# Will this change to a Trainium2 kernel pass its check?

The kernel runs 3 model parts in a row (internlm, longf, tinymoe) on the 8 cores of one Trainium2 chip. It is written with Tile and Bass and kept as a source tree under src/, which a build step joins into one file. The check builds it, runs it in the instruction-level simulator with the race detector on, and compares the outputs with a reference. The source before the change passes.

## The change

~~~diff
--- a/src/internlm/attend.py
+++ b/src/internlm/attend.py
@@ -1,5 +1,5 @@
 from src.common import softmax
-from src.internlm.config import GROUP, TILES
+from src.internlm.config import FIRST, GROUP, TILES
 def where(k, u):
     i, g = u // GROUP, u % GROUP
     if i < TILES - 1:
@@ -32,5 +32,9 @@
     softmax.mix_pe(k, u, k.bank[7][:, 0:128], [k.t.v[:, j] for j in range(i + 1)], [(k.s.ve, i + 1), (k.s.me, u)])
 def mixed_dve(k, u):
     i, g = u // GROUP, u % GROUP
-    softmax.mixed(k, u, k.bank[7][:, 0:128], k.t.mine[:, i, 128 * g : 128 * g + 128], k.nc.vector)
+    mix, mine = k.bank[7][:, 0:128], k.t.mine[:, i]
+    if i == 0:
+        softmax.mixed(k, u, mix.rearrange("e (q t) -> e q t", t=FIRST), mine.rearrange("e (q h t) -> e h q t", h=GROUP, t=FIRST)[:, g], k.nc.vector)
+    else:
+        softmax.mixed(k, u, mix, mine[:, 128 * g : 128 * g + 128], k.nc.vector)
 
--- a/src/internlm/config.py
+++ b/src/internlm/config.py
@@ -5,12 +5,11 @@
 SCALE = 0.088388348
 UNITS = TILES * GROUP
 FIRST = 32
-OWN = FIRST + 128
 RANGES = ((0, 384), (768, 640))
 BLOCKS = 8
-STEPS = ((0, 3, 0), (3, 6, 1), (6, 8, 1))
+STEPS = ((0, 3, 0), (3, 7, 1), (7, 8, 1))
 MIX0_IN, MIX1_IN = 8 * 2, 4 * 8 + 4 * 4
-MIX_OUT = 8 * 2 + 2 * 2 * 8 + 2 * 2 * 4
+MIX0_OUT, MIX1_OUT = 8 * 2, 2 * 2 * 8 + 2 * 2 * 4
 def block(ap, b):
     return ap[:, 0:384].rearrange("p (q b) -> p b q", b=3)[:, b] if b < 3 else ap[:, 128 * b : 128 * b + 128]
 def tile_of(rank):
--- a/src/internlm/deliver.py
+++ b/src/internlm/deliver.py
@@ -1,9 +1,10 @@
 from src.common.exchange import send
 from src.common.routes import CORES, EIGHT, IDS, rank, to_any
-from src.internlm.config import BLOCKS, FIRST, MIX_OUT, columns_of, tile_of
+from src.internlm.config import BLOCKS, FIRST, MIX1_OUT, columns_of, tile_of
+from src.internlm.gather import sent_first
 def pe(k):
     pe, t, s = k.nc.tensor, k.t, k.s
-    pe.wait_ge(s.ys, 4)
+    pe.wait_ge(s.ys, 3)
     pe.wait_ge(s.ge, 2)
     for src, bank, n in ((t.yT, 2, 128), (t.yT0, 3, FIRST)):
         for b in range(BLOCKS):
@@ -11,7 +12,8 @@
         last.then_inc(s.nt, 1)
 def act(k):
     a, t, s = k.nc.scalar, k.t, k.s
-    a.wait_ge(s.x1s, MIX_OUT)
+    a.wait_ge(s.x1s, MIX1_OUT)
+    sent_first(k, a)
     for n, (dst, bank, rows) in enumerate(((t.yn, 2, 128), (t.yn0, 3, FIRST))):
         a.wait_ge(s.nt, n + 1)
         src = k.bank16[bank][0:rows]
--- a/src/internlm/gather.py
+++ b/src/internlm/gather.py
@@ -1,21 +1,22 @@
 from src.common.exchange import send_all
 from src.common.routes import IDS, NEAR, order, rank
-from src.internlm.config import FIRST, GROUP, MIX_OUT, OWN, tile_of
+from src.internlm.config import FIRST, GROUP, MIX0_OUT, MIX1_OUT, tile_of
 def pool(k, i):
     g, t, s = k.nc.gpsimd, k.t, k.s
     for arm in g.switch_core_id(n=IDS):
         g.wait_ge(s.me, GROUP * (i + 1))
-        to, moves = t.mixT[:, rank(arm)], {}
-        for peer in order(rank(arm)):
-            if i == 0:
-                lo = FIRST * (tile_of(peer) - 1)
-                moves[peer] = [(to[:, h, 0:FIRST], t.mine[:, 0, 128 * h + lo : 128 * h + lo + FIRST], 0) for h in range(GROUP)]
-            elif i == tile_of(peer):
-                moves[peer] = [(to[:, h, FIRST:OWN], t.mine[:, i, 128 * h : 128 * h + 128], 0) for h in range(GROUP)]
-        if i:
-            send_all(g, arm, moves, s.x1r1, s.x1s)
-        else:
-            send_all(g, arm, moves, s.x1r0, s.x1s, NEAR, 16)
+        me = rank(arm)
+        to = t.mixT[:, me].rearrange("e h t -> e (h t)")
+        send_all(g, arm, {peer: [(to, t.mine[:, i], 0)] for peer in order(me) if i == tile_of(peer)}, s.x1r1, s.x1s)
+def first_pool(k):
+    g, t, s = k.nc.gpsimd, k.t, k.s
+    for arm in g.switch_core_id(n=IDS):
+        g.wait_ge(s.me, GROUP)
+        me = rank(arm)
+        to, mine = t.mixT0[:, me].rearrange("e h t -> e (h t)"), t.mine[:, 0].rearrange("e (q n) -> e q n", n=GROUP * FIRST)
+        send_all(g, arm, {peer: [(to, mine[:, tile_of(peer) - 1], 0)] for peer in order(me)}, s.x1r0, s.x1s0, NEAR, 8)
 def sent_pool(k):
-    k.nc.gpsimd.wait_ge(k.s.x1s, MIX_OUT)
+    k.nc.gpsimd.wait_ge(k.s.x1s, MIX1_OUT)
+def sent_first(k, engine):
+    engine.wait_ge(k.s.x1s0, MIX0_OUT)
 
--- a/src/internlm/output.py
+++ b/src/internlm/output.py
@@ -1,8 +1,10 @@
 from src.common.matmul import accumulate
-from src.internlm.config import CHUNKS, FIRST, MIX0_IN, MIX1_IN, OWN, STEPS, UNITS, block
+from src.internlm.config import BLOCKS, CHUNKS, FIRST, MIX0_IN, MIX1_IN, STEPS, UNITS, block
 def blocks(k, n):
     lo, hi, bank = STEPS[n]
-    return k.bank[bank][:, 0 : OWN * (hi - lo)].rearrange("p (b t) -> p b t", t=OWN)
+    return k.bank[bank][:, 0 : 128 * (hi - lo)].rearrange("p (b t) -> p b t", t=128)
+def first_blocks(k):
+    return k.bank[STEPS[2][2]][:, 128 : 128 + FIRST * BLOCKS].rearrange("p (b t) -> p b t", t=FIRST)
 def begin_pe(k, n):
     pe, t, s, y, (lo, hi, _) = k.nc.tensor, k.t, k.s, blocks(k, n), STEPS[n]
     if n == 0:
@@ -12,25 +14,30 @@
         k.stream.wait(pe, "wo_rest")
         pe.wait_ge(s.te, UNITS)
     else:
-        pe.wait_ge(s.ys, 3)
+        pe.wait_ge(s.ys, 2)
     for b in range(lo, hi):
-        pe.matmul(y[:, b - lo, 0:FIRST], block(t.xo0, b), t.ident[0:FIRST, 0:FIRST], start=b == lo, stop=False, skip_group_check=True)
-    for b in range(lo, hi):
-        pe.matmul(y[:, b - lo, FIRST:OWN], block(t.xo, b), t.ident, start=False, stop=False, skip_group_check=True)
+        pe.matmul(y[:, b - lo], block(t.xo, b), t.ident, start=b == lo, stop=False, skip_group_check=True)
     if n == 0:
-        pe.wait_ge(s.x1r0, MIX0_IN)
         pe.wait_ge(s.x1r1, MIX1_IN)
 def block_pe(k, n, b, first=0, end=CHUNKS):
     t, (lo, hi, _) = k.t, STEPS[n]
     pairs = ((block(t.wo[:, c], b), t.mixT[:, c // 2, c % 2]) for c in range(first, end))
     last = accumulate(k.nc.tensor, blocks(k, n)[:, b - lo], pairs, new=False, done=end == CHUNKS)
-    if b == hi - 1 and end == CHUNKS:
+    if n < 2 and b == hi - 1 and end == CHUNKS:
         last.then_inc(k.s.oo, 1)
+def first_pe(k):
+    pe, t, y = k.nc.tensor, k.t, first_blocks(k)
+    for b in range(BLOCKS):
+        pe.matmul(y[:, b], block(t.xo0, b), t.ident[0:FIRST, 0:FIRST], start=False, stop=False, skip_group_check=True)
+    pe.wait_ge(k.s.x1r0, MIX0_IN)
+    for b in range(BLOCKS):
+        last = accumulate(pe, y[:, b], ((block(t.wo[:, c], b), t.mixT0[:, c // 2, c % 2]) for c in range(CHUNKS)), new=False)
+    last.then_inc(k.s.oo, 1)
 def dve(k, n):
-    dve, t, y, (lo, hi, _) = k.nc.vector, k.t, blocks(k, n), STEPS[n]
+    dve, t, (lo, hi, _) = k.nc.vector, k.t, STEPS[n]
     dve.wait_ge(k.s.oo, n + 1)
-    own = dve.tensor_copy(t.yT[:, lo:hi], y[:, :, FIRST:OWN])
-    if n == 0:
-        own.then_inc(k.s.ys, 1)
-    dve.tensor_copy(t.yT0[:, lo:hi], y[:, :, 0:FIRST]).then_inc(k.s.ys, 1)
+    last = dve.tensor_copy(t.yT[:, lo:hi], blocks(k, n))
+    if n == 2:
+        last = dve.tensor_copy(t.yT0, first_blocks(k))
+    last.then_inc(k.s.ys, 1)
 
--- a/src/internlm/plan.py
+++ b/src/internlm/plan.py
@@ -11,11 +11,11 @@
     "yT": (R1 + 36992, (128, 8, 128), BF), "yT0": (R1 + 39040, (128, 8, 32), BF), "yn": (R1 + 39552, (128, 1024), BF), "yn0": (R1 + 30336, (32, 1024), BF),
     "junk": (R4, (128, 2048), BF),
     "x": (A, (128, 5, 2048), BF), "wq": (A + 20480, (128, 16, 256), BF), "wk": (A + 28672, (128, 16, 128), BF), "wv": (A + 32768, (128, 16, 128), BF),
-    "wo": (B, (128, 16, 1024), BF), "mixT": (B + 32768, (128, 8, 2, 160), BF),
+    "wo": (B, (128, 16, 1024), BF), "mixT": (B + 32768, (128, 8, 2, 128), BF), "mixT0": (B + 36864, (128, 8, 2, 32), BF),
 }
 LOCAL = "idl con sq tx xe acc rp ra ve kt ke sc mx ex rc nm pt te pv me oo ys nt nv".split()
 REMOTE = ["x1r0", "x1r1", "y0r"]
-SENT = ["x1s", "y0s"]
+SENT = ["x1s", "x1s0", "y0s"]
 def load(k):
     t, ins, load = k.t, k.ins, k.stream.load
     rows = lambda i: (t.x[:, i], ins["internlm_x"][128 * i : 128 * i + 128, :])
--- a/src/longf/attend.py
+++ b/src/longf/attend.py
@@ -11,7 +11,7 @@
     if u == FIRST_UNIT:
         free = [(k.s.ld, 2), (k.s.la, 2), (k.s.con, RANKED)]
     else:
-        free = {1: [], 2: [(k.s.ys, 2)]}.get(u - FIRST_UNIT, [(k.s.ex, u - 2)])
+        free = {1: [], 2: [(k.s.ys, 1)]}.get(u - FIRST_UNIT, [(k.s.ex, u - 2)])
     if u == FIRST_UNIT + HEADS:
         free = [*free, (k.s.x2h, HALO)]
     rows, b = slice(64 * (h % 2), 64 * (h % 2) + 64), h // 2
--- a/src/longf/handover.py
+++ b/src/longf/handover.py
@@ -23,6 +23,8 @@
         g.tensor_copy(t.lown, t.lx[:, l, :, :, lo : lo + 64]).then_inc(s.xl, 1)
 def out_sp(k):
     k.nc.sync.wait_ge(k.s.x2s, X_OUT)
+    k.nc.sync.wait_ge(k.s.x2r0, X_IN)
+    k.nc.sync.wait_ge(k.s.x2r1, X_IN)
 def halo_out_sp(k):
     k.nc.sync.wait_ge(k.s.x2hs, HALO)
 def sent_pool(k):
--- a/src/longf/mlp.py
+++ b/src/longf/mlp.py
@@ -50,7 +50,7 @@
     if q == 0:
         if tile == 0:
             pe.wait_ge(s.xf, 1)
-            pe.wait_ge(s.ys, 4)
+            pe.wait_ge(s.ys, 3)
             pe.wait_ge(s.gp, 3)
             k.stream.wait(pe, "bdown", "wd")
         for lo, hi in parts:
--- a/src/order/attention.py
+++ b/src/order/attention.py
@@ -11,6 +11,7 @@
     plan.load_rest(k)
     lplan.load_small(k)
     mplan.load_small(k)
+    mplan.load_pieces(k, 1, 2)
     k.here = k.nc.sync.partition_id() == 0
 def pe(k):
     warm.ones_pe(k, 8, 6)
@@ -141,7 +142,6 @@
         project.sums(k, 0, half, k.nc.gpsimd)
     for half in range(2):
         project.sums(k, 1, half, k.nc.gpsimd)
-    gather.pool(k, 0)
     for half in range(2):
         project.sums(k, 2, half, k.nc.gpsimd)
     gather.pool(k, 1)
--- a/src/order/longf.py
+++ b/src/order/longf.py
@@ -1,33 +1,34 @@
 from src.common import warm
+from src.internlm import gather
 from src.internlm import output as first
 from src.longf import attend, handover, plan, project, scatter
 from src.tinymoe import plan as mplan
 def sp(k):
     handover.out_sp(k)
-    mplan.load_pieces(k, 1, 3)
+    mplan.load_pieces(k, 2, 3)
     plan.load_output(k)
     mplan.load_pieces(k, 3, 4)
     plan.load_up(k)
 def pe(k):
     first.begin_pe(k, 1)
-    for b in (3, 4, 5):
+    for b in (3, 4, 5, 6):
         first.block_pe(k, 1, b)
-    warm.pe(k, 14, 6)
+    warm.pe(k, 10, 6)
     for n in range(2):
         project.pe(k, n)
     for u in (10, 11, 12):
         attend.scores_pe(k, u)
     first.begin_pe(k, 2)
     attend.turn_pe(k, 10)
-    first.block_pe(k, 2, 6, 0, 8)
+    first.block_pe(k, 2, 7, 0, 4)
     attend.turn_pe(k, 11)
     attend.mix_pe(k, 10)
-    first.block_pe(k, 2, 6, 8, 16)
+    first.block_pe(k, 2, 7, 4, 8)
     attend.turn_pe(k, 12)
     attend.mix_pe(k, 11)
-    first.block_pe(k, 2, 7, 0, 8)
+    first.block_pe(k, 2, 7, 8, 12)
     attend.mix_pe(k, 12)
-    first.block_pe(k, 2, 7, 8, 16)
+    first.block_pe(k, 2, 7, 12, 16)
     for u in (13, 14, 15):
         attend.scores_pe(k, u)
     attend.turn_pe(k, 13)
@@ -50,6 +51,7 @@
 def pool(k):
     handover.sent_pool(k)
     handover.halo_pool(k)
+    gather.first_pool(k)
     scatter.pool(k)
 PROGRAMS = (sp, pool, pe, act, dve)
 
--- a/src/order/mlp.py
+++ b/src/order/mlp.py
@@ -15,8 +15,8 @@
     enter.sent_sp(k)
 def pe(k):
     gates.pe(k)
+    first.first_pe(k)
     output.begin_pe(k)
-    warm.pe(k, 12, 6)
     output.pe(k)
     warm.pe(k, 3, 6)
     output.pair_pe(k)
@@ -50,9 +50,9 @@
         enter.squares_act(k)
         enter.rms_act(k)
 def dve(k):
-    first.dve(k, 2)
     gates.diagonal_dve(k)
     gates.dve(k)
+    first.dve(k, 2)
     output.dve(k)
     mlp.turned_dve(k)
     output.rest_dve(k)
~~~

## Review

The diff moves first.dve(k, 2) behind gates.diagonal_dve and gates.dve in src/order/mlp.py and puts first.first_pe behind gates.pe. This look asks what order each engine of that phase follows around the hunks, and which calls stand ahead of the moved ones.

~~~text
$ cat -n src/order/mlp.py | sed -n '1,75p'
1	from src.common import warm
2	from src.internlm import deliver
3	from src.internlm import output as first
4	from src.longf import finish, mlp, output, parts, plan, scatter
5	from src.tinymoe import enter, gates
6	from src.tinymoe import plan as mplan
7	def sp(k):
8	    scatter.out_sp(k)
9	    plan.load_down(k)
10	    mplan.load_pieces(k, 4, 5)
11	    mlp.out_sp(k)
12	    mplan.load_pieces(k, 5, 7)
13	    parts.out_sp(k)
14	    mplan.load_pieces(k, 7, 8)
15	    enter.sent_sp(k)
16	def pe(k):
17	    gates.pe(k)
18	    output.begin_pe(k)
19	    warm.pe(k, 12, 6)
20	    output.pe(k)
21	    warm.pe(k, 3, 6)
22	    output.pair_pe(k)
23	    warm.pe(k, 7, 6)
24	    mlp.turn_pe(k)
25	    warm.pe(k, 26, 6)
26	    for q in range(3):
27	        mlp.up_pe(k, q)
28	    for tile in range(2):
29	        for q in range(3):
30	            mlp.down_pe(k, tile, q)
31	    deliver.pe(k)
32	    warm.pe(k, 16, 5)
33	    finish.pe(k)
34	    for _ in enter.owners(k.nc.tensor):
35	        warm.pe(k, 8, 5)
36	        enter.pair_pe(k)
37	        warm.pe(k, 3, 5)
38	        enter.pick_pe(k)
39	        warm.pe(k, 26, 5)
40	def act(k):
41	    output.act(k)
42	    k.nc.scalar.preload_act_table_set("gelu_apprx_tanh_and_others")
43	    for q in range(3):
44	        mlp.gelu_act(k, q)
45	    k.nc.scalar.preload_act_table_set("natural_log_exp_and_others")
46	    parts.copy_act(k)
47	    deliver.act(k)
48	    finish.act(k)
49	    for _ in enter.owners(k.nc.scalar):
50	        enter.squares_act(k)
51	        enter.rms_act(k)
52	def dve(k):
53	    first.dve(k, 2)
54	    gates.diagonal_dve(k)
55	    gates.dve(k)
56	    output.dve(k)
57	    mlp.turned_dve(k)
58	    output.rest_dve(k)
59	    parts.copy_dve(k)
60	    parts.add_dve(k)
61	    finish.dve(k)
62	    for _ in enter.owners(k.nc.vector):
63	        enter.scale_dve(k)
64	        enter.picked_dve(k)
65	def pool(k):
66	    mlp.share_pool(k)
67	    parts.pool(k, 0)
68	    parts.pool(k, 1)
69	    deliver.pool(k, range(3, 8))
70	    enter.pool(k)
71	    deliver.pool(k, range(3))
72	PROGRAMS = (sp, pool, pe, act, dve)
~~~

The hunk lines show pe with gates.pe at line 17 ahead of output.begin_pe, and dve with first.dve(k, 2) at line 53 ahead of gates.diagonal_dve and gates.dve, lines 54 and 55. This look asks which banks, tiles and semaphores the gates calls use, since the moved first_pe and first.dve use bank STEPS[2][2].

~~~text
$ cat -n src/tinymoe/gates.py | sed -n '1,60p'
1	from src.common.types import ALU
2	from src.longf.config import FIRST_UNIT, UNITS
3	from src.tinymoe.config import EXPERTS, TOKENS
4	def diagonal_dve(k):
5	    dve, t, gp = k.nc.vector, k.t, k.s.gp
6	    k.stream.wait(dve, "gates")
7	    dve.wait_ge(k.s.idl, 16)
8	    dve.wait_ge(k.s.xl, 1)
9	    dve.tensor_copy(t.gtf, t.gt).then_inc(gp, 1)
10	    dve.wait_ge(gp, 1)
11	    for e in range(EXPERTS):
12	        last = dve.tensor_scalar(t.diag[:, e], t.ident[0:TOKENS, 0:TOKENS], t.gtf[:, e : e + 1], None, ALU.mult)
13	    last.then_inc(gp, 1)
14	def pe(k):
15	    pe, t, s = k.nc.tensor, k.t, k.s
16	    pe.wait_ge(s.gp, 2)
17	    pe.wait_ge(s.me, FIRST_UNIT + UNITS)
18	    pe.matmul(k.bank[7][:, 0 : EXPERTS * TOKENS], t.ones[0:TOKENS, :], t.diag.rearrange("t e u -> t (e u)"), start=True, stop=True).then_inc(s.gq, 1)
19	def dve(k):
20	    dve, t, s = k.nc.vector, k.t, k.s
21	    dve.wait_ge(s.gq, 1)
22	    dve.tensor_copy(t.gb.rearrange("p e t -> p (e t)"), k.bank[7][:, 0 : EXPERTS * TOKENS]).then_inc(s.gp, 1)
~~~

gates.py shows bank 7, t.gtf, t.diag and t.gb, with semaphores gp, gq, me and xl. From the output.py and gather.py hunks, wo, mixT0 and xo0 are now read up to first_pe, and mine up to first_pool. This look asks where these internlm tiles lie, with their bases.

~~~text
$ cat -n src/internlm/plan.py | sed -n '1,60p'
1	from src.common.arena import A, B, R1, R4
2	from src.common.routes import IDS, rank
3	from src.common.types import BF, F32
4	from src.internlm.config import CHUNKS, FIRST, TILES, columns_of, tile_of
5	PLACES = {
6	    "gain": (R1, (128, 16), BF), "cs": (R1 + 32, (128, 2, 5, 64), BF), "ssq": (R1 + 1312, (128, 8), F32), "rms": (R1 + 1344, (128, 8), F32),
7	    "lnv": (R1 + 1376, (128, 8), F32), "stat": (R1 + 1408, (128, 16, 4), F32), "rot": (R1 + 1664, (128, 2, 4, 3, 64), F32),
8	    "qk": (R1 + 7808, (128, 2, 3, 128), BF), "qkT": (R1 + 9344, (128, 3, 640), BF), "v": (R1 + 13184, (128, 5, 128), BF), "hT": (R1 + 14464, (128, 2, 16, 128), BF),
9	    "p": (R1 + 22656, (128, 2, 640), BF), "pn": (R1 + 25216, (128, 2, 640), BF), "pT": (R1 + 27776, (128, 2, 640), BF),
10	    "mine": (R1 + 30336, (128, 5, 256), BF), "xo": (R1 + 32896, (128, 1024), BF), "xo0": (R1 + 34944, (32, 1024), BF),
11	    "yT": (R1 + 36992, (128, 8, 128), BF), "yT0": (R1 + 39040, (128, 8, 32), BF), "yn": (R1 + 39552, (128, 1024), BF), "yn0": (R1 + 30336, (32, 1024), BF),
12	    "junk": (R4, (128, 2048), BF),
13	    "x": (A, (128, 5, 2048), BF), "wq": (A + 20480, (128, 16, 256), BF), "wk": (A + 28672, (128, 16, 128), BF), "wv": (A + 32768, (128, 16, 128), BF),
14	    "wo": (B, (128, 16, 1024), BF), "mixT": (B + 32768, (128, 8, 2, 160), BF),
15	}
16	LOCAL = "idl con sq tx xe acc rp ra ve kt ke sc mx ex rc nm pt te pv me oo ys nt nv".split()
17	REMOTE = ["x1r0", "x1r1", "y0r"]
18	SENT = ["x1s", "y0s"]
19	def load(k):
20	    t, ins, load = k.t, k.ins, k.stream.load
21	    rows = lambda i: (t.x[:, i], ins["internlm_x"][128 * i : 128 * i + 128, :])
22	    by_chunk = lambda n: ins["internlm_" + n].rearrange("(p c) n -> p c n", c=CHUNKS)
23	    half = lambda dst, n, h: (dst[:, 8 * h : 8 * h + 8], by_chunk(n)[:, 8 * h : 8 * h + 8])
24	    by_tile = lambda n: ins["internlm_" + n].rearrange("(i p) e -> p i e", p=128)
25	    load("x0", rows(0))
26	    load("gain", (t.gain, ins["internlm_g_a"].rearrange("(p c) -> p c", c=CHUNKS)))
27	    numbers = {w: k.stream.book(w, 2) for w in ("wk", "wv")}
28	    for h in range(2):
29	        for w in ("wk", "wv"):
30	            k.stream.start(numbers[w][h], *half(getattr(t, w), "w_" + w[1], h))
31	        if h == 0:
32	            load("x1", rows(1))
33	    load("wq", half(t.wq, "w_q", 0), half(t.wq, "w_q", 1))
34	    load("x2", rows(2))
35	    load("turn", (t.cs[:, 0], by_tile("cos")), (t.cs[:, 1], by_tile("sin")))
36	    for i in range(3, TILES):
37	        load(f"x{i}", rows(i))
38	def load_output(k):
39	    t, x, w = k.t, k.ins["internlm_x"], k.ins["internlm_w_o"].rearrange("(c p) n -> p c n", p=128)
40	    numbers = k.stream.book("xo", 4), k.stream.book("wo_first", 4)
41	    for arm in k.nc.sync.switch_core_id(n=IDS):
42	        me = rank(arm)
43	        rows = [(t.xo, 128 * tile_of(me), 128), (t.xo0, FIRST * (tile_of(me) - 1), FIRST)]
44	        own = [(dst[:, to : to + n], x[r : r + m, lo : lo + n]) for dst, r, m in rows for lo, to, n in columns_of(me)]
45	        lo, to, n = columns_of(me)[0]
46	        first = [(t.wo[:, c : c + 4, to : to + n], w[:, c : c + 4, lo : lo + n]) for c in range(0, CHUNKS, 4)]
47	        for j, part in zip((*numbers[0], *numbers[1]), (*own, *first)):
48	            k.stream.start(j, *part)
49	def load_rest(k):
50	    w, numbers = k.ins["internlm_w_o"].rearrange("(c p) n -> p c n", p=128), k.stream.book("wo_rest", 8)
51	    for arm in k.nc.sync.switch_core_id(n=IDS):
52	        lo, to, n = columns_of(rank(arm))[1]
53	        for j, (c, a) in zip(numbers, ((c, a) for c in range(0, CHUNKS, 4) for a in (0, n // 2))):
54	            k.stream.start(j, k.t.wo[:, c : c + 4, to + a : to + a + n // 2], w[:, c : c + 4, lo + a : lo + a + n // 2])
~~~

internlm/plan.py lines 10 to 14 place wo at B, mixT at B + 32768, mine and yn0 both at R1 + 30336, xo0 at R1 + 34944. The hunks lengthen the lives of wo, mine and xo0. This look asks which other places in src/ are built on the same bases, and what the bases are.

~~~text
$ grep -rnE '\((A|B|C|D|E|R[0-9]|LOW|HIGH|TOP)( [+-] [^,]*)?, \(|^[A-Z0-9, ]+ = .*[0-9]{3,}|arena' src
src/tinymoe/config.py:1:WIDTH, FEATURES, TOKENS = 1536, 512, 96
src/tinymoe/config.py:6:HALF = 384
src/tinymoe/config.py:7:SLICE = 192
src/tinymoe/plan.py:1:from src.common.arena import R1, R2, R4, SLOTS
src/tinymoe/plan.py:7:    "h": (R1 + 41600, (128, 3, 12, 32), BF), "y2": (R2 + 28288, (96, 1536), BF), "part": (R2 + 3712, (128, 12, 96), BF),
src/tinymoe/plan.py:8:    "sg": (R2 + 19072, (128, 2, 4, 96), F32), "hid3": (R2 + 12928, (128, 2, 4, 96), BF),
src/tinymoe/plan.py:9:    "got": (R4, (128, 8, 96), BF), "goth": (R4 + 1536, (64, 8, 96), BF), "gm": (R4 + 6400, (128, 12), BF), "gt": (R4 + 6432, (96, 5), BF),
src/tinymoe/plan.py:10:    "gtf": (R4 + 6464, (96, 5), F32), "gb": (R4 + 6496, (128, 5, 96), F32), "xn": (R4 + 8416, (128, 384), BF), "hown": (R4 + 9184, (64, 12, 32), BF), "hx": (R1 + 14464, (64, 3, 12, 32), BF),
src/tinymoe/plan.py:11:    "tb": (R4 + 9952, (96, 192), BF), "diag": (R2 + 3712, (96, 5, 96), BF),
src/main.py:4:from src.common import arena, consts, stream
src/main.py:33:    k.t = arena.place(nc, {**consts.PLACES, **internlm.PLACES, **longf.PLACES, **tinymoe.PLACES})
src/main.py:34:    k.bank, k.bank16, k.every = arena.banks(nc)
src/internlm/config.py:1:TOKENS, WIDTH, HEAD = 640, 2048, 128
src/internlm/config.py:5:SCALE = 0.088388348
src/internlm/config.py:8:OWN = FIRST + 128
src/internlm/config.py:9:RANGES = ((0, 384), (768, 640))
src/internlm/project.py:3:COLUMNS = {"wk": (256, 384), "wv": (384, 512), "wq": (0, 256)}
src/internlm/plan.py:1:from src.common.arena import A, B, R1, R4
src/internlm/plan.py:6:    "gain": (R1, (128, 16), BF), "cs": (R1 + 32, (128, 2, 5, 64), BF), "ssq": (R1 + 1312, (128, 8), F32), "rms": (R1 + 1344, (128, 8), F32),
src/internlm/plan.py:7:    "lnv": (R1 + 1376, (128, 8), F32), "stat": (R1 + 1408, (128, 16, 4), F32), "rot": (R1 + 1664, (128, 2, 4, 3, 64), F32),
src/internlm/plan.py:8:    "qk": (R1 + 7808, (128, 2, 3, 128), BF), "qkT": (R1 + 9344, (128, 3, 640), BF), "v": (R1 + 13184, (128, 5, 128), BF), "hT": (R1 + 14464, (128, 2, 16, 128), BF),
src/internlm/plan.py:9:    "p": (R1 + 22656, (128, 2, 640), BF), "pn": (R1 + 25216, (128, 2, 640), BF), "pT": (R1 + 27776, (128, 2, 640), BF),
src/internlm/plan.py:10:    "mine": (R1 + 30336, (128, 5, 256), BF), "xo": (R1 + 32896, (128, 1024), BF), "xo0": (R1 + 34944, (32, 1024), BF),
src/internlm/plan.py:11:    "yT": (R1 + 36992, (128, 8, 128), BF), "yT0": (R1 + 39040, (128, 8, 32), BF), "yn": (R1 + 39552, (128, 1024), BF), "yn0": (R1 + 30336, (32, 1024), BF),
src/internlm/plan.py:12:    "junk": (R4, (128, 2048), BF),
src/internlm/plan.py:13:    "x": (A, (128, 5, 2048), BF), "wq": (A + 20480, (128, 16, 256), BF), "wk": (A + 28672, (128, 16, 128), BF), "wv": (A + 32768, (128, 16, 128), BF),
src/internlm/plan.py:14:    "wo": (B, (128, 16, 1024), BF), "mixT": (B + 32768, (128, 8, 2, 160), BF),
src/common/arena.py:2:CONST = 16512
src/common/arena.py:3:R1 = CONST + 3136
src/common/arena.py:4:R2 = R1 + 43904
src/common/arena.py:5:R4 = R2 + 41504
src/common/arena.py:6:A = R4 + 10336
src/common/arena.py:7:PIECE = 12288
src/common/arena.py:9:C = B + 37888
src/common/arena.py:11:SLOTS = [A, A + PIECE, A + 2 * PIECE, R1 + 1664, *(zone + n * PIECE for zone in (B, C) for n in range(3))]
src/common/stream.py:1:RING, SHORT = 16, 1024
src/common/routes.py:4:IDS = 128
src/common/consts.py:3:from src.common.arena import CONST
src/common/consts.py:6:NEG = -float(2**100)
src/longf/config.py:1:WIDTH, HEADS, HEAD = 768, 3, 64
(54 lines in all)
~~~

The list was cut at 40 of 54 lines. It shows diag and part at R2 + 3712, hx at R1 + 14464, and arena.py line 11 with SLOTS from PIECE, A, R1 + 1664, B and C. This look asks which pieces land in which slots, and where tinymoe's loads and tiles meet wo and mixT0.

~~~text
$ cat -n src/tinymoe/plan.py | sed -n '1,60p'
1	from src.common.arena import R1, R2, R4, SLOTS
2	from src.common.stream import SHORT
3	from src.common.types import BF, F32
4	from src.internlm.config import TILES
5	from src.tinymoe.config import CHUNKS, PIECES
6	PLACES = {
7	    "h": (R1 + 41600, (128, 3, 12, 32), BF), "y2": (R2 + 28288, (96, 1536), BF), "part": (R2 + 3712, (128, 12, 96), BF),
8	    "sg": (R2 + 19072, (128, 2, 4, 96), F32), "hid3": (R2 + 12928, (128, 2, 4, 96), BF),
9	    "got": (R4, (128, 8, 96), BF), "goth": (R4 + 1536, (64, 8, 96), BF), "gm": (R4 + 6400, (128, 12), BF), "gt": (R4 + 6432, (96, 5), BF),
10	    "gtf": (R4 + 6464, (96, 5), F32), "gb": (R4 + 6496, (128, 5, 96), F32), "xn": (R4 + 8416, (128, 384), BF), "hown": (R4 + 9184, (64, 12, 32), BF), "hx": (R1 + 14464, (64, 3, 12, 32), BF),
11	    "tb": (R4 + 9952, (96, 192), BF), "diag": (R2 + 3712, (96, 5, 96), BF),
12	    **{f"piece{j}": (SLOTS[j % len(SLOTS)], (128, 4, 1536) if kind == "down" else (128, 12, 512), BF) for j, (kind, _) in enumerate(PIECES)},
13	}
14	LOCAL = "gp gq rq xs hp hw hr hs mg mu sl sb hd dw yy pd pa sm su".split()
15	REMOTE = ["x5r", "x6r", "x7r"]
16	SENT = ["x5s", "x6s", "x7s"]
17	EARLY = 8
18	def room(k, j):
19	    s = k.s
20	    if j == 0:
21	        return [(s.tx, 6), (s.sq, 9)]
22	    if j < 3:
23	        return [(s.tx, 2 * TILES), (s.sq, 3 * TILES), (s.acc, TILES)]
24	    if j == 3:
25	        return [(s.pv, 10)]
26	    if j < 7:
27	        return [(s.oo, 3)]
28	    if j < 10:
29	        return [(s.lo, 1), (s.up, 3), (s.dn, 2)][: j - 6]
30	    return [(s.mg, 1), (s.mu, 1), (s.mg, 2), (s.mu, 2), (s.dw, 1)][j - 10 : j - 9]
31	def load_small(k):
32	    k.stream.load("gates", (k.t.gt, k.ins["tinymoe_gates"][:]))
33	    k.stream.load("gm", (k.t.gm, k.ins["tinymoe_g_m"].rearrange("(p c) -> p c", c=CHUNKS)))
34	def load_pieces(k, lo, hi):
35	    for j in range(lo, hi):
36	        kind, e = PIECES[j]
37	        dst, src = getattr(k.t, f"piece{j}"), k.ins["tinymoe_w_" + kind][e]
38	        if kind == "down":
39	            src, step = src.rearrange("(f p) n -> p f n", p=128), 1
40	        else:
41	            src, step = src.rearrange("(p c) n -> p c n", c=CHUNKS), 2 if j < EARLY else 4
42	        for sem, value in room(k, j):
43	            k.nc.sync.wait_ge(sem, value)
44	        k.stream.load(f"piece{j}", *((dst[:, c : c + step], src[:, c : c + step]) for c in range(0, dst.shape[1], step)), cut=SHORT // 2 if j == 0 else SHORT if j < EARLY else None)
~~~

The same list ended before longf/plan.py, whose load_output, load_up and load_down are called in src/order/longf.py and src/order/mlp.py. This look asks where the longf tiles and weights lie, and whether any reach wo, mixT0, mine or xo0 before first_pe or first_pool.

~~~text
$ cat -n src/longf/plan.py | sed -n '1,70p'
1	from src.common.arena import C, R2
2	from src.common.stream import SHORT
3	from src.common.types import BF, F32
4	from src.longf.config import B_K, B_Q, B_V, HALF
5	PLACES = {
6	    "q": (R2, (128, 2, 256), BF), "kk": (R2 + 1024, (128, 2, 384), BF), "vv": (R2 + 2560, (128, 3, 192), BF),
7	    "lx": (R2 + 3712, (128, 2, 2, 3, 128), BF), "lown": (R2 + 8320, (128, 2, 3, 64), BF), "lmix": (R2 + 9088, (64, 3, 256), BF),
8	    "mixo": (R2 + 10624, (128, 6, 64), BF), "tmp": (R2 + 11392, (128, 384), F32), "x1": (R2 + 12928, (128, 384), F32),
9	    "x1b": (R2 + 14464, (128, 384), BF), "x1T": (R2 + 15232, (128, 3, 2, 64), BF), "xg": (R2 + 16000, (128, 4, 3, 2, 64), BF), "hid": (R2 + 19072, (128, 6, 256), BF),
10	    "part2": (R2 + 22144, (128, 2, 768), BF), "got2": (R2 + 28288, (128, 4, 384), BF), "sum2": (R2 + 31360, (128, 2, 384), F32),
11	    "y1b": (R2 + 34432, (128, 384), BF), "rows": (R2 + 35200, (128, 1536), BF), "vec": (R2 + 38272, (128, 4, 384), BF),
12	    "bn": (R2 + 41408, (128, 6), F32), "mv": (R2 + 41440, (128, 2), F32),
13	    "ln": (R2 + 41472, (128, 8), F32),
14	    "wq2": (C, (128, 6, 192), BF), "wk2": (C + 2304, (128, 6, 192), BF), "wv2": (C + 4608, (128, 6, 192), BF), "wo2": (C + 6912, (128, 6, 768), BF),
15	    "wu": (C + 16128, (128, 6, 768), BF), "wd": (C + 25344, (128, 6, 768), BF), "y1": (R2 + 22144, (128, 8, 384), BF),
16	}
17	LOCAL = "lk lq ld la xl lo st pr rs ct xb xf xt xv up ge dn dc dd zz yb".split()
18	REMOTE = ["x2r0", "x2r1", "x2h", "x3r", "x4r", "x4b", "y1c", "y1r"]
19	SENT = ["x2s", "x2hs", "x3s", "x4s", "x4bs", "y1cs", "y1s"]
20	def load_heads(k):
21	    by_chunk = lambda n: k.ins["longf_" + n].rearrange("(h p c) n -> p h c n", h=2, c=3)
22	    heads = [(dst.rearrange("p (h c) n -> p h c n", h=2), by_chunk(n)) for dst, n in ((k.t.wq2, "w_q"), (k.t.wk2, "w_k"), (k.t.wv2, "w_v"))]
23	    k.stream.load("heads", *heads)
24	    k.stream.load("biases", *((k.t.rows[64:65, at : at + 192], k.ins["longf_" + n][:].unsqueeze(0)) for at, n in ((B_V, "b_v"), (B_Q, "b_q"), (B_K, "b_k"))))
25	def load_small(k):
26	    t, ins = k.t, k.ins
27	    row = lambda n, lo, hi: ins["longf_" + n][lo:hi].unsqueeze(0)
28	    half = lambda n, h: row(n, HALF * h, HALF * h + HALF).to_broadcast([64, HALF])
29	    k.stream.load("bo", (t.rows[0:1, 768:1536], row("b_o", 0, 768)))
30	    k.stream.load("vec", *((t.vec[64 * h : 64 * h + 64, j], half(n, h)) for j, n in enumerate(("g_a", "b_a", "g_m", "b_m")) for h in range(2)))
31	    k.stream.load("bup", (t.rows[0:1, 0:768], row("b_up", 0, 768)))
32	    k.stream.load("bdown", (t.rows[32:33, 0:768], row("b_down", 0, 768)))
33	def load_rows(k, name, dst, source):
34	    src = k.ins["longf_" + source].rearrange("(c p) n -> p c n", p=128)
35	    k.stream.load(name, *((dst[:, c], src[:, c]) for c in range(6)), cut=SHORT)
36	def load_output(k):
37	    load_rows(k, "wo2", k.t.wo2, "w_o")
38	def load_up(k):
39	    load_rows(k, "wu", k.t.wu, "w_up")
40	def load_down(k):
41	    load_rows(k, "wd", k.t.wd, "w_down")
~~~

tinymoe/plan.py puts diag at R2 + 3712, where longf/plan.py line 7 puts lx; pieces 4 to 6 wait for oo 3. Hazards: diag over lx once first.dve(k, 2) stands later; counts of x1s, x1s0, x1r0; bank 1 start flags; pool and sp blocking. This look asks what dve, pe, pool and act do before the phase of the gates.

~~~text
$ cat -n src/order/longf.py | sed -n '1,60p'
1	from src.common import warm
2	from src.internlm import output as first
3	from src.longf import attend, handover, plan, project, scatter
4	from src.tinymoe import plan as mplan
5	def sp(k):
6	    handover.out_sp(k)
7	    mplan.load_pieces(k, 1, 3)
8	    plan.load_output(k)
9	    mplan.load_pieces(k, 3, 4)
10	    plan.load_up(k)
11	def pe(k):
12	    first.begin_pe(k, 1)
13	    for b in (3, 4, 5):
14	        first.block_pe(k, 1, b)
15	    warm.pe(k, 14, 6)
16	    for n in range(2):
17	        project.pe(k, n)
18	    for u in (10, 11, 12):
19	        attend.scores_pe(k, u)
20	    first.begin_pe(k, 2)
21	    attend.turn_pe(k, 10)
22	    first.block_pe(k, 2, 6, 0, 8)
23	    attend.turn_pe(k, 11)
24	    attend.mix_pe(k, 10)
25	    first.block_pe(k, 2, 6, 8, 16)
26	    attend.turn_pe(k, 12)
27	    attend.mix_pe(k, 11)
28	    first.block_pe(k, 2, 7, 0, 8)
29	    attend.mix_pe(k, 12)
30	    first.block_pe(k, 2, 7, 8, 16)
31	    for u in (13, 14, 15):
32	        attend.scores_pe(k, u)
33	    attend.turn_pe(k, 13)
34	    for u in (14, 15):
35	        attend.turn_pe(k, u)
36	        attend.mix_pe(k, u - 1)
37	    attend.mix_pe(k, 15)
38	def act(k):
39	    for n in range(2):
40	        project.act(k, n)
41	    for step, u in zip("xxtxttxxtxtt", (10, 11, 10, 12, 11, 12, 13, 14, 13, 15, 14, 15)):
42	        (attend.exp_act if step == "x" else attend.turned_act)(k, u)
43	def dve(k):
44	    first.dve(k, 1)
45	    for n in range(2):
46	        project.dve(k, n)
47	    steps = {"m": attend.max_dve, "w": attend.weigh_dve, "o": attend.mixed_dve}
48	    for step, u in zip("mmwmwowoommwmwowoo", (10, 11, 10, 12, 11, 10, 12, 11, 12, 13, 14, 13, 15, 14, 13, 15, 14, 15)):
49	        steps[step](k, u)
50	def pool(k):
51	    handover.sent_pool(k)
52	    handover.halo_pool(k)
53	    scatter.pool(k)
54	PROGRAMS = (sp, pool, pe, act, dve)
~~~

longf/plan.py and tinymoe/plan.py give lx and diag one start, R2 + 3712, with diag 960 bytes long and lx 3072. This look asks which lines of src/ touch lx or diag, or wait for or increment ld, la, xl, x2r0, x2r1 and gp.

~~~text
$ grep -rnE '\.(lx|diag|lown|ld|la|lq|xl|x2r0|x2r1|x2s|gp|gq|mixo)\b' src
src/tinymoe/gates.py:5:    dve, t, gp = k.nc.vector, k.t, k.s.gp
src/tinymoe/gates.py:8:    dve.wait_ge(k.s.xl, 1)
src/tinymoe/gates.py:12:        last = dve.tensor_scalar(t.diag[:, e], t.ident[0:TOKENS, 0:TOKENS], t.gtf[:, e : e + 1], None, ALU.mult)
src/tinymoe/gates.py:16:    pe.wait_ge(s.gp, 2)
src/tinymoe/gates.py:18:    pe.matmul(k.bank[7][:, 0 : EXPERTS * TOKENS], t.ones[0:TOKENS, :], t.diag.rearrange("t e u -> t (e u)"), start=True, stop=True).then_inc(s.gq, 1)
src/tinymoe/gates.py:21:    dve.wait_ge(s.gq, 1)
src/tinymoe/gates.py:22:    dve.tensor_copy(t.gb.rearrange("p e t -> p (e t)"), k.bank[7][:, 0 : EXPERTS * TOKENS]).then_inc(s.gp, 1)
src/longf/handover.py:11:        send_all(g, arm, {peer: [(t.lx[:, l, me % 2], t.yT[:, 0:3], 0)] for peer in order(me)[::2]}, getattr(s, f"x2r{l}"), s.x2s, NEAR)
src/longf/handover.py:15:        g.wait_ge(s.ld, 1)
src/longf/handover.py:16:        g.wait_ge(s.la, 1)
src/longf/handover.py:20:        g.wait_ge(s.x2r0, X_IN)
src/longf/handover.py:21:        g.wait_ge(s.x2r1, X_IN)
src/longf/handover.py:23:        g.tensor_copy(t.lown, t.lx[:, l, :, :, lo : lo + 64]).then_inc(s.xl, 1)
src/longf/handover.py:25:    k.nc.sync.wait_ge(k.s.x2s, X_OUT)
src/longf/handover.py:29:    k.nc.gpsimd.wait_ge(k.s.x2s, X_OUT)
src/longf/output.py:11:    pe.wait_ge(s.xl, 1)
src/longf/output.py:16:            pe.matmul(y[h].rearrange("t (q c) -> t c q", c=3)[:, c], t.lown[:, h, c], t.ident, start=False, stop=False, skip_group_check=True)
src/longf/output.py:22:            last = pe.matmul(y[h], t.mixo[:, c], t.wo2[:, c, HALF * h : HALF * h + HALF], start=False, stop=c == CHUNKS - 1, skip_group_check=True)
src/longf/mlp.py:54:            pe.wait_ge(s.gp, 3)
src/longf/project.py:18:    x = [t.lx[:, l, c // 3, c % 3] for c in range(CHUNKS)]
src/longf/project.py:25:    accumulate(pe, qacc[:, 128:320], ((x[c], t.wv2[:, c]) for c in range(CHUNKS)), new=False).then_inc(s.lq, 1)
src/longf/project.py:32:    dve.tensor_scalar(t.q[0:64, 1, here], acc[0:64, 128:256], SCALE, None, ALU.mult).then_inc(k.s.ld, 1)
src/longf/project.py:35:    a.wait_ge(k.s.lq, n + 1)
src/longf/project.py:37:    a.copy(t.vv[:, l], acc[:, 128:320]).then_inc(k.s.la, 1)
src/longf/attend.py:12:        free = [(k.s.ld, 2), (k.s.la, 2), (k.s.con, RANKED)]
src/longf/scatter.py:11:            moves[peer] = [(t.mixo[64 * (n % 2) : 64 * (n % 2) + 64, n // 2], t.lmix[:, h, lo : lo + 64], 64 * (n % 2)) for h, n in heads]
~~~

The gather hunk replaces two moves per peer by one and sends with NEAR, 8 in place of NEAR, 16, while MIX0_IN stays 8 * 2. This look asks how send_all in src/common/exchange.py turns moves into transfers and semaphore increments.

~~~text
$ cat -n src/common/exchange.py | sed -n '1,60p'
1	from concourse.bass_core_rust import Dst, RemoteDMATransfer
2	from src.common.routes import ALL, for_signal, near, rank, route, shares
3	def send(g, to, out, in_, recv, sent):
4	    pid, rid, mask = to
5	    g.remote_dma(out, in_, recv, sent, pid, rid, mask)
6	def port(partition):
7	    return partition % 32 // 4 * 2 + partition // 64
8	def dealt(moves, engines, turn, rows):
9	    visits = {}
10	    for out, in_, base in moves:
11	        for lo in range(0, out.shape[0], rows):
12	            visits.setdefault(port(base + lo), []).append((out[lo : lo + rows], in_[lo : lo + rows]))
13	    pieces = [(p, visits[p][n]) for n in range(max(map(len, visits.values()))) for p in sorted(visits) if n < len(visits[p])]
14	    for e in range(engines):
15	        mine = pieces[e::engines]
16	        first = turn * max(1, len({p for p, _ in mine}) // 4) % len(mine)
17	        yield [piece for _, piece in mine[first:] + mine[:first]]
18	def send_all(g, arm, moves, recv, sent, own=ALL, rows=4):
19	    transfers = []
20	    for close in (True, False):
21	        peers = [p for p in moves if near(arm, p) == close]
22	        for peer, engines in zip(peers, shares(own if close else route(arm, peers[0])[2], len(peers)) if peers else ()):
23	            pid, rid, _ = route(arm, peer)
24	            for engine, pieces in zip(engines, dealt(moves[peer], len(engines), rank(arm), rows)):
25	                pieces = [([in_], [Dst(out, rid=rid, pnc=pid, write_sem=recv)]) for out, in_ in pieces]
26	                transfers.append(RemoteDMATransfer(dma_engine_mask=1 << engine, pieces=pieces))
27	    g.remote_dma_fused(transfers, local_sem=sent)
28	def signal(g, arm, peer, recv, sent):
29	    pid, rid, mask = for_signal(arm, peer)
30	    g.remote_sem_update(recv, sent, pid, rid, mask)
~~~

Diag over lx: xl follows the lown copy (handover.py:23), and pe reads lx in project.pe before mixes. exchange.py sends, for each peer, one transfer per engine of that peer's share. New hazard: gates.pe's gp 2 once came after first.dve(k, 2). This look asks which banks src/longf uses and what pe waits for there.

~~~text
$ grep -rnE 'bank|every|pe\.wait_ge|dve\.wait_ge|def .*(pe|dve)\(' src/longf
src/longf/parts.py:6:def copy_dve(k):
src/longf/parts.py:23:def add_dve(k):
src/longf/parts.py:25:    dve.wait_ge(k.s.x4b, PART_IN)
src/longf/parts.py:27:    dve.wait_ge(k.s.xf, 1)
src/longf/parts.py:28:    dve.wait_ge(zz, 1)
src/longf/parts.py:30:    dve.wait_ge(zz, 2)
src/longf/output.py:5:    return [k.bank[0][64 * h : 64 * h + 64, 0:HALF] for h in range(2)]
src/longf/output.py:6:def begin_pe(k):
src/longf/output.py:9:    pe.wait_ge(s.ex, FIRST_UNIT + UNITS)
src/longf/output.py:10:    pe.wait_ge(s.con, PAIR)
src/longf/output.py:11:    pe.wait_ge(s.xl, 1)
src/longf/output.py:17:def pe(k):
src/longf/output.py:19:    pe.wait_ge(s.x3r, MIX_IN)
src/longf/output.py:24:def pair_pe(k):
src/longf/output.py:26:def dve(k):
src/longf/output.py:27:    dve, t, s, y = k.nc.vector, k.t, k.s, k.bank[0][:, 0:HALF]
src/longf/output.py:29:    dve.wait_ge(s.lo, 1)
src/longf/output.py:34:def rest_dve(k):
src/longf/mlp.py:7:def turn_pe(k):
src/longf/mlp.py:9:    pe.wait_ge(s.te, FIRST_UNIT + UNITS)
src/longf/mlp.py:10:    pe.wait_ge(s.xb, 1)
src/longf/mlp.py:12:        last = pe.transpose(k.bank16[4][:, 128 * c : 128 * c + 128], k.t.x1b[:, 128 * c : 128 * c + 128], k.t.ident)
src/longf/mlp.py:14:def turned_dve(k):
src/longf/mlp.py:16:    k.nc.vector.tensor_copy(k.t.x1T.rearrange("p c h t -> p (c h t)"), k.bank16[4][:, 0:HALF]).then_inc(k.s.xv, 1)
src/longf/mlp.py:26:def up_pe(k, q):
src/longf/mlp.py:27:    pe, t, s, acc = k.nc.tensor, k.t, k.s, k.bank[ROWS[q]]
src/longf/mlp.py:30:        pe.wait_ge(s.me, FIRST_UNIT + UNITS)
src/longf/mlp.py:36:        pe.wait_ge(s.x4r, X1_IN)
src/longf/mlp.py:44:    k.nc.scalar.activation(k.t.hid[:, 2 * q : 2 * q + 2].rearrange("p f t -> p (f t)"), k.bank[ROWS[q]], ACT.Gelu_apprx_tanh).then_inc(k.s.ge, 1)
src/longf/mlp.py:46:    return k.every[:, 6 * tile : 6 * tile + 2].rearrange("p b n -> p (b n)")[:, 0:768]
src/longf/mlp.py:47:def down_pe(k, tile, q):
src/longf/mlp.py:52:            pe.wait_ge(s.xf, 1)
src/longf/mlp.py:53:            pe.wait_ge(s.ys, 4)
src/longf/mlp.py:54:            pe.wait_ge(s.gp, 3)
src/longf/mlp.py:58:    pe.wait_ge(s.ge, q + 1)
src/longf/project.py:6:def pe(k, n):
src/longf/project.py:10:        pe.wait_ge(s.ex, 10)
src/longf/project.py:12:    kacc, qacc = k.bank[KBANK[n]], k.bank[QBANK[n]]
src/longf/project.py:17:    pe.wait_ge(getattr(s, f"x2r{l}"), X_IN)
src/longf/project.py:26:def dve(k, n):
(63 lines in all)
~~~

src/longf uses bank 0 in output.py, bank 4 in turn_pe, ROWS[q] in up_pe, and banks 0, 1, 6, 7 in down_pe, behind ys. The attend.py lines were cut. This look asks what ROWS, KBANK and QBANK hold, who waits on ys, and what orders x and wq reads before acc, sq and tx.

~~~text
$ grep -rnE 'ROWS\b.*=|BANK\b.*=|\bs\.ys\b|s\.acc\b|\.acc,|s\.sq\b|\.tx, 1|t\.wq\b|t\.x\[|SCORES|bank\[1\]|x1r0|x1s0|def (begin|new)|bank\[.*u|X_IN.*=' src
src/tinymoe/gates.py:18:    pe.matmul(k.bank[7][:, 0 : EXPERTS * TOKENS], t.ones[0:TOKENS, :], t.diag.rearrange("t e u -> t (e u)"), start=True, stop=True).then_inc(s.gq, 1)
src/tinymoe/down.py:2:BANK = (0, 1, 2, 7)
src/tinymoe/experts.py:3:BANK = {"gate": (3, 5), "up": (4, 6)}
src/tinymoe/reduce.py:28:    k.nc.vector.tensor_copy(k.t.tb, k.bank[5][0:TOKENS, 0:SLICE]).then_inc(k.s.su, 1)
src/tinymoe/reduce.py:29:    k.nc.vector.tensor_copy(k.t.y2[:, 0:SLICE], k.bank[5][0:TOKENS, 0:SLICE]).then_inc(k.s.su, 1)
src/tinymoe/config.py:5:SOURCES, ROWS = 3, 32
src/tinymoe/plan.py:21:        return [(s.tx, 6), (s.sq, 9)]
src/tinymoe/plan.py:23:        return [(s.tx, 2 * TILES), (s.sq, 3 * TILES), (s.acc, TILES)]
src/tinymoe/enter.py:17:    k.nc.tensor.matmul(k.bank[4][:, 388:389], k.t.pair, k.t.ln[:, 4:5], start=True, stop=True).then_inc(k.s.rq, 1)
src/tinymoe/enter.py:33:            last = pe.matmul(out, columns[:, c], t.pick[:, ROWS * h : ROWS * h + ROWS], start=True, stop=True, skip_group_check=True)
src/tinymoe/enter.py:57:        pe.matmul(k.bank[5 + r][:, 0 : ROWS * CHUNKS], t.rep[0:64, :], t.hx[:, r], start=True, stop=True).then_inc(s.hr, 1)
src/tinymoe/enter.py:63:        rows = k.bank[5 + r][:, 0 : ROWS * CHUNKS].rearrange("p (c t) -> p c t", c=CHUNKS)
src/internlm/turn.py:8:    chunks = t.x[:, i].rearrange("t (p c) -> t c p", c=CHUNKS)
src/internlm/turn.py:14:        last.then_inc(k.s.tx, 1)
src/internlm/turn.py:20:        dve.wait_ge(k.s.acc, i - 1)
src/internlm/norm.py:6:    a, t, sq = k.nc.scalar, k.t, k.s.sq
src/internlm/norm.py:10:    a.activation(t.junk, t.x[:, i], ACT.Square, accum_out=t.ssq[:, i : i + 1]).then_inc(sq, 1)
src/internlm/output.py:6:def begin_pe(k, n):
src/internlm/output.py:15:        pe.wait_ge(s.ys, 3)
src/internlm/output.py:21:        pe.wait_ge(s.x1r0, MIX0_IN)
src/internlm/output.py:34:        own.then_inc(k.s.ys, 1)
src/internlm/output.py:35:    dve.tensor_copy(t.yT0[:, lo:hi], y[:, :, 0:FIRST]).then_inc(k.s.ys, 1)
src/internlm/project.py:19:        last.then_inc(k.s.acc, 1)
src/internlm/project.py:26:    dve.wait_ge(k.s.sq, 3 * i + 3)
src/internlm/project.py:27:    dve.wait_ge(k.s.acc, i + 1)
src/internlm/project.py:42:    a.wait_ge(k.s.sq, 3 * i + 3)
src/internlm/plan.py:17:REMOTE = ["x1r0", "x1r1", "y0r"]
src/internlm/plan.py:21:    rows = lambda i: (t.x[:, i], ins["internlm_x"][128 * i : 128 * i + 128, :])
src/internlm/plan.py:33:    load("wq", half(t.wq, "w_q", 0), half(t.wq, "w_q", 1))
src/internlm/attend.py:32:    softmax.mix_pe(k, u, k.bank[7][:, 0:128], [k.t.v[:, j] for j in range(i + 1)], [(k.s.ve, i + 1), (k.s.me, u)])
src/internlm/deliver.py:6:    pe.wait_ge(s.ys, 4)
src/internlm/gather.py:18:            send_all(g, arm, moves, s.x1r0, s.x1s, NEAR, 16)
src/common/warm.py:5:        k.nc.tensor.matmul(k.bank[bank], k.t.ones, rows, start=True, stop=True)
src/common/warm.py:9:        k.nc.tensor.matmul(k.bank[bank], k.t.ident, rows, start=True, stop=True)
src/common/softmax.py:34:        last = pe.transpose(bank[:, lo : lo + 128], k.t.pn[:, u % 2, lo : lo + 128], k.t.ident)
src/longf/handover.py:8:        g.wait_ge(s.ys, 1)
src/longf/config.py:13:X_IN, X_OUT, HALO = 2 * 2, 4 * 2, 8
src/longf/config.py:14:MIX_IN, MIX_OUT = 4 * 4, 4 * 4
src/longf/output.py:6:def begin_pe(k):
src/longf/mlp.py:6:ROWS = (2, 3, 5)
(46 lines in all)
~~~

mlp.py:6 gives ROWS as banks 2, 3 and 5, so up_pe leaves bank 1 alone; ys is waited for at, among other places, handover.py:8, output.py:15 and deliver.py:6. The lines did not show KBANK or QBANK, nor what precedes acc. From first_blocks: what does start do to untouched columns of bank 1?

~~~text
$ grep -rnE 'start=(True|False)|stop=(True|False)|pending.?zero|zero.?region|2 ?KB.*(start|zero)|has_written|skip_group_check|accumulation (flag|group|bit)' docs
(library or docs, not printed)
~~~

02-psum.md lines 14, 129 and 161 say that a start clears the written bits, not the data, across its bank in the 32-partition quadrants that the matmul writes, and that a later matmul without start overwrites wherever the bit is clear; so first_blocks need no start of their own as long as no other matmul writes their columns after step 2's start. Open for want of lines: softmax.mixed on three-axis views, the waits before acc, and the banks of longf/attend.py. The question for the check is whether the changed kernel passes.

## Verdict

1. The change moves the FIRST rows' send to first_pool, and their matmuls and copy into the mlp phase.
2. Cycle: first.dve(k, 2) needs oo 3 from first_pe, which stands behind gates.pe's wait for gp 2 (gates.py:16). diagonal_dve gives gp 2 and now runs ahead of first.dve, so no cycle there. halo_pool waits for ld, la, x2r0 and x2r1, none from first_pe.
3. diag lies on lx (R2 + 3712). Before the change diagonal_dve stood behind both oo 3 and xl 1; now xl 1 is left, which follows the lown copy and x2r0, x2r1 (handover.py:20-23); pe's lx reads precede the mixes, likely awaited by dve.
4. Bank 1: gp 2 formerly implied that dve had emptied it. Now output.py uses bank 0, turn_pe bank 4, up_pe banks 2, 3, 5; down_pe waits for ys 3. Step 2's start clears bank 1's bits, so first_pe overwrites.
5. Memory: mixT ends at B + 36864, mixT0 at B + 37888, where C begins. Pieces 4 to 6 wait for oo 3. yn0 lies on mine, but deliver.act waits for both sent counts.
6. Counts: send_all makes one transfer per engine, so one move per peer likely leaves 16 and 48 intact.
7. Open: softmax.mixed, acc before piece1, attend.py's banks. The weightiest risk, bank 1 and the gates order, comes out safe.

Forecast: passes.

## The check

~~~text
tile_stack_internlm_longf_tinymoe.py: 44 modules, 1606 lines
Relative error of output 0 in the simulator: 3.439e-03
Relative error of output 1 in the simulator: 5.694e-03
Relative error of output 2 in the simulator: 6.913e-03
1 passed
~~~

## What the pass rests on

The run passed: three outputs with relative errors from 3.439e-03 to 6.913e-03, so the order of dve against gates.pe held. From the last hunk of the diff and gates.py lines 13 and 16, this patch asks whether the place of first.dve(k, 2) behind the gates calls is what keeps pe and dve from waiting on each other.

The dve order in src/order/mlp.py puts gates.diagonal_dve ahead of first.dve(k, 2). diagonal_dve raises gp to 2, gates.pe waits for gp 2, and first_pe stands behind gates.pe on pe and gives the third increment of oo, for which first.dve(k, 2) waits. With first.dve(k, 2) put back at the head of dve, dve should wait for oo 3 while pe waits for gp 2, and neither can go on: a deadlock.

~~~diff
--- a/src/order/mlp.py
+++ b/src/order/mlp.py
@@ -50,9 +50,9 @@
         enter.squares_act(k)
         enter.rms_act(k)
 def dve(k):
+    first.dve(k, 2)
     gates.diagonal_dve(k)
     gates.dve(k)
-    first.dve(k, 2)
     output.dve(k)
     mlp.turned_dve(k)
     output.rest_dve(k)
~~~

Deadlock: dve should stand in first.dve(k, 2) at oo 3 and pe in gates.pe at gp 2, so first_pe likely never starts. The message likely names the semaphores oo and gp.

~~~text
tile_stack_internlm_longf_tinymoe.py: 44 modules, 1606 lines
E   concourse.bass_interp.DeadlockException: Deadlock detected!
Core 4 deadlocked waiting for Sem161 (st), sem=0 is_ge 4 in I-16736
Core 4 deadlocked waiting for Sem176 (gp), sem=0 is_ge 2 in I-13045
Core 4 deadlocked waiting for Sem151 (oo), sem=2 is_ge 3 in I-17179
Core 4 deadlocked waiting for Sem168 (xv), sem=0 is_ge 1 in I-10769:  PL RemoteDMAHostgenTriggerAnt wait:S[xv]>=1 out=[dt.bfloat16@timed_kernel/xg_147_set+49152:[[1536, 4], [1, 384]], dt.bfloat16@timed_kernel/xg_147_set+61440:[[1536, 4], [1, 384]], dt.bfloat16@timed_kernel/xg_147_set+73728:[[1536, 4], [1, 384]], dt.bfloat16@timed_kernel/xg_147_set+86016:[[1536, 4], [1, 384]], dt.bfloat16@timed_kernel/xg_147_set:[[1536, 4], [1, 384]], dt.bfloat16@timed_kernel/xg_147_set+12288
Core 4 deadlocked waiting for Sem151 (oo), sem=2 is_ge 3 in I-10537
(cores stuck: [0, 1, 2, 3, 4, 5, 6, 7]; every core's waits and its program are in check.log)
1 failed
~~~

## Why

In src/order/mlp.py the changed dve runs gates.diagonal_dve before first.dve(k, 2). diagonal_dve brings gp to 2, for which gates.pe waits; behind gates.pe on pe, first_pe gives the third increment of oo, for which first.dve(k, 2) waits. The changed kernel passed. With first.dve(k, 2) put back at the head of dve, the run deadlocked: core 4 stood at gp=0 waiting for 2 and at oo=2 waiting for 3. These runs do not isolate the other points, such as bank 1's start flags, diag lying on lx, or the transfer counts.

In both passing versions pe's third oo increment and its wait for gp 2 stood in the same order as dve's wait for oo 3 and its gp increments (oo first before the change, gp first after it); the version that crossed them deadlocked.

Read before the verdict: src/order/mlp.py:1-75, src/tinymoe/gates.py:1-60, src/internlm/plan.py:1-60, src/tinymoe/plan.py:1-60, src/longf/plan.py:1-70, src/order/longf.py:1-60, src/common/exchange.py:1-60.
